# Will this change to a Trainium2 kernel pass its check?

The kernel runs 3 model parts in a row (pythia1b, helium, granmoe) on the 8 cores of one Trainium2 chip. It is written with Tile and Bass and kept as a source tree under src/, which a build step joins into one file. The check builds it, runs it in the instruction-level simulator with the race detector on, and compares the outputs with a reference. The source before the change passes.

## The change

~~~diff
--- a/src/granmoe/finish.py
+++ b/src/granmoe/finish.py
@@ -23,5 +23,7 @@
     k.hold(k.pe, arrival(k, "z"))
     out = k.a.f32(bank, P, 256)
     k.hold(k.dve, add_parts(k, out, k.a["recv_z"]))
-    k.done("dve", k.dve.scalar_tensor_tensor(k.a["g_out"], out, RESIDUAL, k.a["g_rows"], ALU.mult, ALU.add))
+    k.hold(k.dve, k.residual_kept)
+    k.decoded = k.done("dve", k.dve.scalar_tensor_tensor(k.a["g_out"], out, RESIDUAL, k.a["g_rows"], ALU.mult, ALU.add))
+    k.release(bank, k.decoded)
 
--- a/src/schedule.py
+++ b/src/schedule.py
@@ -32,12 +32,12 @@
         section.finish("rows_h1", *k.pieces_h[1])
         section.finish("recv_z", k.part_z)
         section.finish("g_rows", k.residual_kept)
+        section.finish("g_out", k.decoded)
     stored(k, "rows_b", store.prompt_b)
     stored(k, "rows_a", store.prompt_a)
     stored(k, "rows_h0", store.helium_0)
     stored(k, "rows_h1", store.helium_1)
     with k.open("final"):
-        g_finish.rows(k, 0)
         exchange.all_sent(k)
     store.decoded(k)
 def finish_first(k, section):
@@ -142,7 +142,8 @@
     g_finish.residual(k, 7)
     take(rows)
     to_root(k, 1)
-    g_body.warm(k, 4)
+    g_body.warm(k, 3)
+    g_finish.rows(k, 0)
 def to_root(k, n):
     piece = row_transfer(k.a[f"rows_h{n}"][:, :OWN], k.a[f"rows_h{n}"])
     exchange.to_root(k, [exchange.Job(f"rows_h{n}", [piece], k.pieces_h[n], from_root=False)])
~~~

## Review

The diff moves g_finish.rows(k, 0) from the section final to the end of a function near line 145 of src/schedule.py, and adds g_out to a list of finishes near line 35. What do the schedule's sections and the order around the section final look like?

~~~text
$ cat -n src/schedule.py | sed -n '1,80p'
1	from src.common import consts, exchange, store, vectors
2	from src.common.exchange import arrival, row_transfer, sent
3	from src.common.kit import take
4	from src.common.shapes import OWN
5	from src.granmoe import body as g_body
6	from src.granmoe import finish as g_finish
7	from src.granmoe import load as g_load
8	from src.granmoe import prepare
9	from src.granmoe import project
10	from src.helium import body as h_body
11	from src.helium import load as h_load
12	from src.helium import norm as h_norm
13	from src.pythia1b import finish, load, norm, prompt, second
14	def run(k):
15	    with k.open("constants", ends=("pool",)) as section:
16	        consts.emit(k)
17	        section.finish("ones", k.ones_made)
18	        norm.constants(k)
19	        prepare.constants(k)
20	    with k.open("first") as section:
21	        layer_one(k)
22	        finish_first(k, section)
23	    with k.open("middle") as section:
24	        forget_first(k)
25	        layer_two(k)
26	        finish_middle(k, section)
27	    with k.open("second") as section:
28	        forget_middle(k)
29	        layer_three(k, *end_of_layer_two(k))
30	        section.finish("rows_a", k.pieces_a[-1])
31	        section.finish("rows_h0", *k.pieces_h[0])
32	        section.finish("rows_h1", *k.pieces_h[1])
33	        section.finish("recv_z", k.part_z)
34	        section.finish("g_rows", k.residual_kept)
35	    stored(k, "rows_b", store.prompt_b)
36	    stored(k, "rows_a", store.prompt_a)
37	    stored(k, "rows_h0", store.helium_0)
38	    stored(k, "rows_h1", store.helium_1)
39	    with k.open("final"):
40	        g_finish.rows(k, 0)
41	        exchange.all_sent(k)
42	    store.decoded(k)
43	def finish_first(k, section):
44	    section.finish("recv_y", k.scaled)
45	    section.finish_loads("w_gate")
46	    finish_banks(k, section, *range(8))
47	    section.finish("h_sq0", k.square_sums)
48	    section.finish("x w_v w_q w_k h_a h_m w_up", k.up_done)
49	    section.finish("w_o w_down hid_a hid_b mix_t", k.down_done)
50	    section.finish("send_p", k.parts_kept)
51	    section.finish("recv_p fold_tmp own_b", k.folded_b)
52	    section.finish("x_own x_a x_b", k.residual_turned)
53	    section.finish("piece rows_b", k.pieces_b[-1])
54	    section.finish("k_past", k.keys_read)
55	    section.finish("keys_t", k.keys_repeated)
56	    section.finish("f_q f_k f_v", k.weights_folded)
57	    section.finish("y_last", k.kept)
58	    section.finish("g_x g_mix", k.cleared)
59	    section.finish("rows_2", k.small["biases"].now())
60	    section.finish_others(k.up_done)
61	    section.finish_loads("h_up_lo h_up_hi h_down g_wo")
62	def finish_middle(k, section):
63	    section.finish("h_hid h_root h_tmp0 h_tmp1", k.joined[-1])
64	    section.finish("h_down recv_x", k.now("pe"))
65	    finish_banks(k, section, 2, 3, 4, 0)
66	    section.finish("w_gate h_up_lo h_up_hi recv_y", k.gate_up_done)
67	    section.finish("h_sq0", k.root_summed)
68	    section.finish("send_x", k.shared)
69	    section.finish("send_h", k.now("dve"), k.now("act"))
70	    section.finish("recv_z", k.parts_cleared)
71	    section.finish_others(k.gate_up_done)
72	def finish_banks(k, section, *numbers):
73	    for n in numbers:
74	        section.finish(f"bank{n}", *k.banks[n].free)
75	def forget_first(k):
76	    k.residual_turned = k.square_sums = k.cleared = k.keys_repeated = None
77	def forget_middle(k):
78	    k.joined, k.parts_cleared = [None] * len(k.joined), None
79	def stored(k, rows, out, *after):
80	    with k.open(rows) as section:
~~~

These lines show the section second ending with finishes for recv_z and g_rows, four stored sections after it, and then the section final. What stands in the rest of src/schedule.py, above all ahead of the new position of g_finish.rows and in end_of_layer_two?

~~~text
$ cat -n src/schedule.py | sed -n '79,155p'
79	def stored(k, rows, out, *after):
80	    with k.open(rows) as section:
81	        store.rows_landed(k, section, rows, *after)
82	    out(k)
83	def layer_one(k):
84	    for sp_half, act_half in zip(load.prompt(k, 0), load.prompt(k, 1)):
85	        k.stream.load(k.sp, *sp_half)
86	        k.stream.load(k.act, *act_half)
87	    vectors.load_gains(k)
88	    vectors.load_small(k)
89	    k.stream.feed(load.projections(k) + load.up(k) + load.out(k))
90	    vectors.load_own(k)
91	    k.stream.feed(g_load.projections(k) + g_load.keys(k))
92	    prompt.projections(k, prompt.front(k))
93	    k.stream.feed(h_load.gate(k), k.k_filled)
94	    prompt.attention_and_up(k)
95	    k.hold(k.pool, k.softmax_done)
96	    project.clear(k)
97	    second.up_first_half(k, range(2))
98	    second.prepare_on_dve(k)
99	    take(second.down(k, "b", range(16)))
100	    second.send_parts(k, "b")
101	    second.turn_keys(k)
102	    second.up_first_half(k, range(2, 8))
103	    second.gather_half_b(k)
104	    up = h_load.up_low(k)
105	    k.stream.feed(up[:3], sent(k, "part_b"))
106	    k.stream.feed(up[3:], arrival(k, "y"), sent(k, "y"))
107	    k.stream.feed(h_load.up_high(k) + h_load.down(k) + g_load.output(k), k.up_done)
108	    prepare.repeat_keys(k)
109	    project.keep_residual(k)
110	    half_a = second.down(k, "a", range(16))
111	    take(half_a, 6)
112	    k.pieces_b = second.turn_rows(k, "b", k.folded_b)
113	    second.send_rows(k, "b", *k.pieces_b, arrival(k, "y"))
114	    prepare.load_library(k)
115	    for n in range(2):
116	        take(half_a, 2)
117	        h_norm.squares(k, n)
118	    take(half_a)
119	    second.send_parts(k, "a", arrival(k, "y"))
120	    h_norm.scale_input(k)
121	    h_norm.add_squares(k)
122	def layer_two(k):
123	    h_body.gate_and_up(k)
124	    exchange.signal(k, "gated", "recv_h0 recv_h1 rows_h0 rows_h1", k.gate_up_done)
125	    h_body.decoded_parts(k)
126	    exchange.gather(k, "x", k.a["send_x"], k.a["recv_x"], k.shared, arrival(k, "read"))
127	def end_of_layer_two(k):
128	    k.stream.feed(g_load.values(k))
129	    folded_a, sort = finish.fold(k, "a"), prepare.sort_values(k)
130	    take(sort, 3)
131	    take(h_body.down_lane(k, 0))
132	    h_body.send_lane(k, 0)
133	    lane_1 = h_body.down_lane(k, 1)
134	    take(lane_1, 2)
135	    second.rows_a(k, folded_a)
136	    return lane_1, sort
137	def layer_three(k, lane_1, sort):
138	    rows = g_body.decode(k, lane_1, sort)
139	    exchange.to_root(k, [g_finish.parts(k)])
140	    take(rows, 1)
141	    to_root(k, 0)
142	    g_finish.residual(k, 7)
143	    take(rows)
144	    to_root(k, 1)
145	    g_body.warm(k, 4)
146	def to_root(k, n):
147	    piece = row_transfer(k.a[f"rows_h{n}"][:, :OWN], k.a[f"rows_h{n}"])
148	    exchange.to_root(k, [exchange.Job(f"rows_h{n}", [piece], k.pieces_h[n], from_root=False)])
~~~

The first hunk changes src/granmoe/finish.py, which the schedule imports as g_finish. Which bank does rows take, what does it wait for, and where is residual_kept set?

~~~text
$ cat -n src/granmoe/finish.py | sed -n '1,40p'
1	from src.common.exchange import Job, arrival
2	from src.common.fold import add_parts
3	from src.common.kit import ALU
4	from src.common.shapes import P
5	from src.granmoe.config import PADDED, RESIDUAL, SEQS
6	def residual(k, bank):
7	    k.bank(bank)
8	    out = k.a.bf16(bank, P, 2, 128)
9	    for i in range(4):
10	        for j in range(2):
11	            last = k.pe.transpose(out[PADDED * i : PADDED * (i + 1), j, :], k.a["g_x"][:, 2 * i + j, :], k.a["ident"])
12	    k.hold(k.dve, k.done("pe", last))
13	    k.residual_kept = k.done("dve", k.dve.tensor_copy(k.a["g_rows"].rearrange("p (q j) -> p j q", j=2), out))
14	    k.release(bank, k.residual_kept)
15	def parts(k):
16	    transfers = []
17	    for first in (0, 2 * PADDED):
18	        rows = slice(first, first + PADDED + SEQS)
19	        transfers.append((lambda rank, rows=rows: k.a["recv_z"][rows, rank, :], k.a["recv_z"][rows, 0, :]))
20	    return Job("z", transfers, (k.part_z,), from_root=False)
21	def rows(k, bank):
22	    k.bank(bank)
23	    k.hold(k.pe, arrival(k, "z"))
24	    out = k.a.f32(bank, P, 256)
25	    k.hold(k.dve, add_parts(k, out, k.a["recv_z"]))
26	    k.done("dve", k.dve.scalar_tensor_tensor(k.a["g_out"], out, RESIDUAL, k.a["g_rows"], ALU.mult, ALU.add))
~~~

rows takes its bank argument 0, holds pe on arrival z and sums recv_z through add_parts; residual_kept comes from a dve copy out of bank 7. The setting of part_z and the placement of recv_z were not shown. From the hunk's warm call: which banks do decode and warm in the body module use, and what does warm emit?

~~~text
$ cat -n src/granmoe/body.py | sed -n '1,80p'
1	from src.common.kit import take
2	from src.common.warm import warm_wide
3	from src.granmoe import attend, project
4	from src.helium import body as h_body
5	from src.helium import finish as h_finish
6	def decode(k, lane_1, sort):
7	    k.act.preload_act_table_set("natural_log_exp_and_others")
8	    lane_0 = h_finish.fold(k)
9	    squared = project.inputs(k, 6)
10	    take(lane_1, 2)
11	    project.root(k, 5, squared)
12	    project.keep(k, 7, project.products(k, 7))
13	    take(sort)
14	    take(lane_1, 2)
15	    found = attend.top(k, 6, attend.scores(k, 6))
16	    take(lane_1)
17	    h_body.send_lane(k, 1)
18	    powers = attend.powers(k, 6, found)
19	    warm(k, 2)
20	    take(lane_0, 2)
21	    attend.sums(k, (5, 7), powers)
22	    mixed = attend.mix(k, 1)
23	    take(lane_0)
24	    warm(k, 1)
25	    k.part_z = attend.output(k, 6, mixed)
26	    warm(k, 4)
27	    rows = h_finish.rows(k, (2, 3), 5)
28	    take(rows, 1)
29	    return rows
30	def warm(k, count):
31	    warm_wide(k, count, 0, k.a["g_wo"][:, 0, :512])
~~~

The finish module showed tiles g_out, g_rows and recv_z and the name part_z, but no placement. Where in src/ are these tiles placed, read and written, and where are the kernel's bank, release, hold and add_parts defined?

~~~text
$ grep -rnE 'g_out|g_rows|recv_z|part_z|add_parts|def (bank|release|hold|done|now|open|finish|finish_others|all_sent|decoded|rows_landed)\b|residual_kept|\.decoded' src
src/schedule.py:33:        section.finish("recv_z", k.part_z)
src/schedule.py:34:        section.finish("g_rows", k.residual_kept)
src/schedule.py:42:    store.decoded(k)
src/schedule.py:70:    section.finish("recv_z", k.parts_cleared)
src/schedule.py:125:    h_body.decoded_parts(k)
src/common/kit.py:20:    def open(self, name, ends=("pe", "act", "dve")):
src/common/kit.py:22:    def hold(self, engine, *marks):
src/common/kit.py:24:    def done(self, engine, inst):
src/common/kit.py:30:    def now(self, engine):
src/common/kit.py:32:    def bank(self, number):
src/common/kit.py:35:    def release(self, number, *marks):
src/common/order.py:14:    def now(self):
src/common/order.py:25:    def finish(self, names, *marks):
src/common/order.py:28:    def finish_others(self, mark):
src/common/order.py:72:def hold(k, engine, marks):
src/common/fold.py:3:def add_parts(k, out, recv):
src/common/exchange.py:47:def all_sent(k):
src/common/store.py:4:def rows_landed(k, section, rows, *more):
src/common/store.py:18:def decoded(k):
src/common/store.py:20:        (k.act, k.sp)[i // 2].dma_start(out=k.outs[2][:, 256 * i : 256 * i + 256], in_=k.a["g_out"][PADDED * i : PADDED * i + SEQS, :])
src/granmoe/body.py:25:    k.part_z = attend.output(k, 6, mixed)
src/granmoe/plan.py:18:    ("recv_z", "w3", 32768, (P, 8, 256), BF16, "gate_up", "final"),
src/granmoe/plan.py:35:    ("g_rows", "w1", SMALL + 3584, (P, 256), F32, "hdown", "final"),
src/granmoe/plan.py:36:    ("g_out", "w1", SMALL + 4608, (P, 256), BF16, "hdown", "final"),
src/granmoe/finish.py:2:from src.common.fold import add_parts
src/granmoe/finish.py:13:    k.residual_kept = k.done("dve", k.dve.tensor_copy(k.a["g_rows"].rearrange("p (q j) -> p j q", j=2), out))
src/granmoe/finish.py:14:    k.release(bank, k.residual_kept)
src/granmoe/finish.py:19:        transfers.append((lambda rank, rows=rows: k.a["recv_z"][rows, rank, :], k.a["recv_z"][rows, 0, :]))
src/granmoe/finish.py:20:    return Job("z", transfers, (k.part_z,), from_root=False)
src/granmoe/finish.py:25:    k.hold(k.dve, add_parts(k, out, k.a["recv_z"]))
src/granmoe/finish.py:26:    k.done("dve", k.dve.scalar_tensor_tensor(k.a["g_out"], out, RESIDUAL, k.a["g_rows"], ALU.mult, ALU.add))
src/granmoe/prepare.py:39:    k.parts_cleared = k.settle("pool", k.pool.memset(k.a["recv_z"], 0.0))
src/granmoe/attend.py:77:    kept = k.done("act", k.act.copy(k.a["recv_z"][:, 0, :], out))
~~~

The grep placed finish in src/common/order.py at line 25 and hold at line 72, and showed that attend.py line 77 writes recv_z on act. What does section.finish declare for a tile whose mark is earlier than a later reader, as part_z would now be for recv_z?

~~~text
$ cat -n src/common/order.py | sed -n '1,80p'
1	from typing import NamedTuple
2	ENGINES = ("pe", "act", "dve", "pool", "sp")
3	class Mark(NamedTuple):
4	    sem: object
5	    value: int
6	    section: str | None
7	class Count:
8	    def __init__(self, k, name, step=1):
9	        self.k, self.sem, self.step, self.value = k, k.tc.alloc_semaphore(name), step, 0
10	    def mark(self, inst):
11	        inst.then_inc(self.sem, self.step)
12	        self.value += self.step
13	        return self.now()
14	    def now(self):
15	        return Mark(self.sem, self.value, self.k.section.name)
16	class Bank:
17	    def __init__(self, number):
18	        self.number, self.free = number, ()
19	class Past(dict):
20	    def __missing__(self, name):
21	        return None
22	class Section:
23	    def __init__(self, k, name, ends):
24	        self.k, self.name, self.ends, self.finished = k, name, ends, {}
25	    def finish(self, names, *marks):
26	        for name in names.split():
27	            self.finished[name] = marks
28	    def finish_others(self, mark):
29	        rest = [name for name in self.k.a.touched if name not in self.finished and not name.startswith("bank")]
30	        self.finish(" ".join(rest), mark)
31	    def finish_loads(self, names):
32	        for name in names.split():
33	            self.finished[name] = self.k.stream.marks(name)
34	    def __enter__(self):
35	        k = self.k
36	        assert k.section is None
37	        k.section, k.seen = self, {}
38	        for count in k.all_counts():
39	            count.value = 0
40	        for bank in k.banks:
41	            bank.free = ()
42	        k.a.touched.clear()
43	        k.loaded = Past()
44	        self.done = {}
45	        k.tc.no_sync_barrier()
46	        self.critical = k.tc.tile_critical(name=self.name, done=self.done)
47	        self.critical.__enter__()
48	        return self
49	    def __exit__(self, kind, value, trace):
50	        k = self.k
51	        if kind is None:
52	            self.list_done()
53	        k.section = None
54	        stop = self.critical.__exit__(kind, value, trace)
55	        if kind is None:
56	            k.tc.no_sync_barrier()
57	        return stop
58	    def list_done(self):
59	        k = self.k
60	        ends = [k.counts[name].now() for name in self.ends if k.counts[name].value]
61	        lists = {(m.sem, m.value): [] for marks in self.finished.values() for m in marks}
62	        free = {f"bank{b.number}": b.free for b in k.banks}
63	        for name in sorted(k.a.touched):
64	            marks = self.finished.get(name) or free.get(name) or ends
65	            for mark in marks:
66	                assert mark.section == self.name, f"{name}: finished at a mark of section {mark.section}"
67	                lists.setdefault((mark.sem, mark.value), []).append(k.a.whole(name))
68	        for c in k.all_counts():
69	            if c.value:
70	                lists.setdefault((c.sem, c.value), [])
71	        self.done.update(lists)
72	def hold(k, engine, marks):
73	    for mark in marks:
74	        if mark is None:
75	            continue
76	        assert mark.section in (None, k.section.name), f"a mark of section {mark.section} is waited for in {k.section.name}"
77	        key = (id(engine), id(mark.sem))
78	        if k.seen.get(key, 0) < mark.value:
79	            engine.wait_ge(mark.sem, mark.value)
80	            k.seen[key] = mark.value
~~~

The same grep placed open, hold, done, now, bank and release between lines 20 and 35 of src/common/kit.py. What does each do, and what does bank 0 wait on when rows takes it right after warm?

~~~text
$ cat -n src/common/kit.py | sed -n '1,75p'
1	from itertools import islice
2	from concourse import mybir
3	from src.common.order import ENGINES, Bank, Count, Section, hold
4	from src.common.stream import Stream
5	ALU = mybir.AluOpType
6	ACT = mybir.ActivationFunctionType
7	class Kit:
8	    def __init__(self, tc, arena, ins, outs):
9	        self.tc, self.nc, self.a, self.ins, self.outs = tc, tc.nc, arena, ins, outs
10	        self.pe, self.act, self.dve = tc.nc.tensor, tc.nc.scalar, tc.nc.vector
11	        self.pool, self.sp = tc.nc.gpsimd, tc.nc.sync
12	        self.counts = {name: Count(self, "count_" + name) for name in ENGINES}
13	        self.banks = [Bank(b) for b in range(8)]
14	        self.section, self.seen = None, {}
15	        self.stream = Stream(self)
16	        self.small = {name: Count(self, "small_" + name, step=16) for name in ("gains", "trig", "biases", "rest")}
17	        self.loaded, self.ports = {}, {}
18	    def all_counts(self):
19	        return [*self.counts.values(), *self.stream.slots, *self.small.values()]
20	    def open(self, name, ends=("pe", "act", "dve")):
21	        return Section(self, name, ends)
22	    def hold(self, engine, *marks):
23	        hold(self, engine, marks)
24	    def done(self, engine, inst):
25	        return self.counts[engine].mark(inst)
26	    def settle(self, engine, inst):
27	        mark = self.done(engine, inst)
28	        self.hold(getattr(self, engine), mark)
29	        return mark
30	    def now(self, engine):
31	        return self.counts[engine].now()
32	    def bank(self, number):
33	        self.hold(self.pe, *self.banks[number].free)
34	        self.banks[number].free = ()
35	    def release(self, number, *marks):
36	        self.banks[number].free += marks
37	def take(steps, n=99):
38	    for _ in islice(steps, n):
39	        pass
~~~

The grep showed add_parts at line 3 of src/common/fold.py, called by rows on recv_z. Which ranks of recv_z does it read, on which engine, and what mark does it return?

~~~text
$ cat -n src/common/fold.py | sed -n '1,30p'
1	from src.common.kit import ALU
2	from src.common.shapes import CORES, P
3	def add_parts(k, out, recv):
4	    for r in range(CORES):
5	        last = k.pe.matmul(out, k.a["ident"], recv[:, r, :], start=r == 0, stop=r == CORES - 1)
6	    return k.done("pe", last)
7	def sum_parts(k, recv):
8	    width = recv.shape[-1]
9	    tmp = k.a["fold_tmp"][:, :, :width]
10	    pairs = recv.rearrange("p (q r) t -> p q r t", r=2)
11	    k.hold(k.dve, k.now("dve"))
12	    yield k.settle("dve", k.dve.tensor_tensor(tmp, pairs[:, 0], pairs[:, 1], ALU.add))
13	    for q in range(2, CORES // 2):
14	        yield k.settle("dve", k.dve.tensor_tensor(tmp, tmp, pairs[:, q], ALU.add))
15	    yield k.settle("dve", k.dve.tensor_tensor(tmp[:, 0, :], tmp[:, 0, :], tmp[:, 1, :], ALU.add))
16	def to_rows(k, own, pieces, bank, engines, *ready):
17	    n, one = pieces[0][0].stop - pieces[0][0].start, len(set(engines)) == 1
18	    banks = [bank if one else bank + m for m in range(len(pieces))]
19	    for b in set(banks):
20	        k.bank(b)
21	    k.hold(k.pe, *ready)
22	    outs = [k.a.bf16(bank, n, len(pieces), 2, P)[:, m] if one else k.a.bf16(banks[m], n, 2, P) for m in range(len(pieces))]
23	    turned, marks = [], []
24	    for (tokens, _), out in zip(pieces, outs):
25	        for j in range(2):
26	            last = k.pe.transpose(out[:, j, :], own[:, j, tokens], k.a["ident"])
27	        turned.append(k.done("pe", last))
28	    for m, (_, piece) in enumerate(pieces):
29	        on, copy = (k.dve, k.dve.tensor_copy) if engines[m] == "dve" else (k.act, k.act.copy)
30	        k.hold(on, turned[-1 if one else m])
~~~

The grep placed all_sent at line 47 of src/common/exchange.py, from which the schedule also takes to_root, gather, arrival and sent. How does to_root send z, what does arrival z count, and could a wait on pe now block ahead of work that another core needs?

~~~text
$ cat -n src/common/exchange.py | sed -n '1,75p'
1	from typing import NamedTuple
2	from concourse.libnrt import PhysicalAddress
3	from concourse.replica_groups import get_dma_mask_from_physical, logical_to_physical_core_id
4	from src.common.order import Mark
5	from src.common.shapes import CORES, OWN
6	NODE_CORES, ALL_ENGINES = 128, 16
7	class Port:
8	    def __init__(self, k, name):
9	        self.arrived, self.sent = (k.tc.alloc_semaphore(f"{kind}_{name}") for kind in ("arrived", "sent"))
10	        self.total, self.own = 0, k.pool.remote_dma_broadcast_local_sem_inc
11	def _open(k, name, after):
12	    port = k.ports[name] = Port(k, name)
13	    k.hold(k.pool, *after)
14	    return port
15	def _send(k, name, out, in_, after, **pattern):
16	    port = _open(k, name, after)
17	    inst = k.pool.remote_dma_broadcast_einops(out, in_, port.arrived, port.sent, **pattern)
18	    port.total = inst.ins.remote_sem_inc()
19	class Job(NamedTuple):
20	    name: str
21	    transfers: list
22	    after: tuple
23	    from_root: bool = True
24	def to_root(k, jobs):
25	    ports = [Port(k, job.name) for job in jobs]
26	    for port, job in zip(ports, jobs):
27	        senders = range(0 if job.from_root else 1, CORES)
28	        port.total, port.own = sum(_engines(r) for r in senders) * len(job.transfers), ALL_ENGINES * len(job.transfers)
29	        k.ports[job.name] = port
30	    for arm in k.pool.switch_core_id(n=NODE_CORES):
31	        rank = arm.logical % CORES
32	        root = PhysicalAddress.from_phys(logical_to_physical_core_id(arm.logical - rank))
33	        mask = get_dma_mask_from_physical(arm.pa.phys, root.phys)
34	        assert mask.bit_count() == _engines(rank)
35	        for port, job in zip(ports, jobs):
36	            for mark in job.after:
37	                k.pool.wait_ge(mark.sem, mark.value)
38	            sent = 0
39	            if rank or job.from_root:
40	                for to, source in job.transfers:
41	                    k.pool.remote_dma(to(rank), source, port.arrived, port.sent, root.pnc, root.rid, mask)
42	                    sent += _engines(rank)
43	            if rank:
44	                k.pool.sem_inc(port.arrived, port.total)
45	            if sent < port.own:
46	                k.pool.sem_inc(port.sent, port.own - sent)
47	def all_sent(k):
48	    for name in k.ports:
49	        k.hold(k.pool, sent(k, name))
50	def _engines(rank):
51	    return ALL_ENGINES if rank < CORES // 2 else 8
52	def arrival(k, name):
53	    return Mark(k.ports[name].arrived, k.ports[name].total, None)
54	def sent(k, name):
55	    return Mark(k.ports[name].sent, k.ports[name].own, None)
56	def signal(k, name, buffers, *after):
57	    port = _open(k, name, after)
58	    inst = k.pool.remote_sem_update_broadcast(port.arrived, port.sent, release=[k.a[buffer] for buffer in buffers.split()])
59	    port.total = inst.ins.remote_sem_inc()
60	def scatter(k, name, send, recv, *after):
61	    _send(k, name, recv, send, after, rearrange="R p S t -> S p R t")
62	def lane_of(ap, lane):
63	    return ap.rearrange("p (i j) t -> p j i t", j=2)[:, lane]
64	def both_lanes(ap):
65	    return ap.rearrange("p (i j) t -> p i (j t)", j=2)
66	def gather(k, name, mine, every, *after):
67	    _send(k, name, every, mine, after, repeat="R p f -> S p R f")
68	def row_transfer(piece, rows):
69	    return lambda rank: rows[:, rank * OWN : (rank + 1) * OWN], piece
~~~

On rank 0, exchange.py lines 39 to 46 send nothing and add nothing to arrived, so arrival z does not order the core's own recv_z slot; rows holds pe on nothing from part_z. From the act copy at attend.py line 77: which marks does output return, and does it release bank 6 or make pe wait?

~~~text
$ cat -n src/granmoe/attend.py | sed -n '30,90p'
30	    k.release(bank, subtracted)
31	    k.hold(k.act, subtracted)
32	    return k.done("act", k.act.activation(k.a["g_p"], diff, ACT.Exp, scale=SCORE_SCALE))
33	def sums(k, banks, powers):
34	    for bank in banks:
35	        k.bank(bank)
36	    k.hold(k.pe, powers)
37	    p, total, new = k.a["g_p"], k.a.f32(banks[0], P, 48), k.a.f32(banks[1], P, 48)
38	    for lane in range(LANES):
39	        rows = rows_of(lane)
40	        last = k.pe.matmul(total, k.a["ones"][:rows, :], p[:rows, lane, :], start=lane == 0, stop=lane == LANES - 1)
41	    summed = k.done("pe", last)
42	    weighed = k.done("pe", k.pe.matmul(new, k.a["pick_new"], p[: NEW + 1, LANES - 1, :], start=True, stop=True))
43	    tmp = k.a["g_tmp"]
44	    k.hold(k.dve, summed)
45	    k.settle("dve", k.dve.reciprocal(tmp[:, 0, :], total))
46	    k.dve.tensor_tensor(tmp[:, 0, :], tmp[:, 0, :], k.a["parity"].rearrange("p r a g -> p (r a g)"), ALU.mult)
47	    k.hold(k.dve, weighed)
48	    v = k.a["g_v"].unsqueeze(2).broadcast_to([P, SEQS, 2])
49	    both = k.dve.tensor_tensor(tmp[:, 1, :].rearrange("p (t g) -> p t g", g=2), new.rearrange("p (t g) -> p t g", g=2), v, ALU.mult)
50	    ready = k.done("dve", both)
51	    for bank in banks:
52	        k.release(bank, ready)
53	def mix(k, bank):
54	    k.bank(bank)
55	    k.hold(k.pe, *k.values_made)
56	    out, p = k.a.f32(bank, P, 48), k.a["g_p"]
57	    for pair in range(PAIRS):
58	        for lane in range(LANES):
59	            v, weights = k.a["v_past"][:, lane, P * pair : P * (pair + 1)], p[:ROWS, lane, 4 * pair : 4 * pair + 4]
60	            last = k.pe.matmul(out[:, 4 * pair : 4 * pair + 4], v, weights, start=lane == 0, stop=lane == LANES - 1)
61	    tmp = k.a["g_tmp"]
62	    k.hold(k.dve, k.done("pe", last), k.now("dve"))
63	    added = k.settle("dve", k.dve.tensor_tensor(tmp[:, 2, :], tmp[:, 1, :], out, ALU.add))
64	    k.release(bank, added)
65	    mixed = k.a["g_mix"][:, :PAIRS].rearrange("p r a g -> p (r a g)")
66	    return k.done("dve", k.dve.tensor_tensor(mixed, tmp[:, 2, :], tmp[:, 0, :], ALU.mult))
67	def output(k, bank, mixed):
68	    k.bank(bank)
69	    k.hold(k.pe, mixed)
70	    out = k.a.f32(bank, P, 256)
71	    for i in range(4):
72	        for g in range(2):
73	            weights = k.a["g_mix"][:, :, :, g].rearrange("p r a -> p (r a)")
74	            rows, w = out[PADDED * i : PADDED * (i + 1), :], k.a["g_wo"][:, g, 256 * i : 256 * i + 256]
75	            last = k.pe.matmul(rows, weights, w, start=g == 0, stop=g == 1)
76	    k.hold(k.act, k.done("pe", last))
77	    kept = k.done("act", k.act.copy(k.a["recv_z"][:, 0, :], out))
78	    k.release(bank, kept)
79	    return kept
~~~

From body.py lines 26 to 28, warm and h_finish.rows(k, (2, 3), 5) follow part_z on the way to the new place of rows. Does h_finish.rows make pe wait for a mark of act later than part_z?

~~~text
$ cat -n src/helium/finish.py | sed -n '1,70p'
1	from src.common.exchange import arrival
2	from src.common.fold import sum_parts
3	from src.common.kit import ALU
4	from src.common.shapes import CORES, HALF, OWN, P
5	ROWS = 96
6	def _piece(k, n, lane):
7	    return k.a[f"rows_h{n}"][:, :OWN].rearrange("p (q j) -> p j q", j=2)[:, lane, :]
8	def fold(k):
9	    k.hold(k.dve, arrival(k, "part_h0"))
10	    yield from sum_parts(k, k.a["recv_h0"])
11	    own = k.dve.tensor_tensor(k.a["own_h"], k.a["fold_tmp"][:, 0, :HALF], k.a["own_b"][:, 0, :], ALU.add)
12	    k.folded_h = k.done("dve", own)
13	def rows(k, banks, bank):
14	    k.pieces_h = [(), ()]
15	    _sum_and_turn(k, 0, banks[0])
16	    yield
17	    k.bank(bank)
18	    k.hold(k.pe, k.folded_h)
19	    out = k.a.bf16(bank, ROWS, 2, P)
20	    for n in range(2):
21	        last = k.pe.transpose(out[:, n, :], k.a["own_h"][:, ROWS * n : ROWS * (n + 1)], k.a["ident"])
22	    k.hold(k.act, k.done("pe", last))
23	    for n in range(2):
24	        k.pieces_h[n] += (k.done("act", k.act.copy(_piece(k, n, 0), out[:, n, :])),)
25	    k.release(bank, k.pieces_h[1][0])
26	    yield
27	    _sum_and_turn(k, 1, banks[1])
28	    yield
29	def _sum_and_turn(k, n, bank):
30	    k.bank(bank)
31	    k.hold(k.pe, arrival(k, "part_h1"))
32	    out, tokens = k.a.f32(bank, ROWS, P), slice(ROWS * n, ROWS * (n + 1))
33	    k.pe.matmul(out, k.a["own_b"][:, 1, tokens], k.a["ident"], start=True, stop=False, skip_group_check=True)
34	    for r in range(CORES):
35	        last = k.pe.matmul(out, k.a["recv_h1"][:, r, tokens], k.a["ident"], start=False, stop=r == CORES - 1, skip_group_check=True)
36	    k.hold(k.act, k.done("pe", last))
37	    kept = k.done("act", k.act.copy(_piece(k, n, 1), out))
38	    k.pieces_h[n] += (kept,)
39	    k.release(bank, kept)
~~~

helium/finish.py shows pe waiting there for folded_h, the part_h1 arrival and bank marks; act copies release banks 2, 3, 5 and attend.py line 78 releases bank 6, while the later bank calls take 7 and 0. From body.py line 31 and plan.py line 36: does warm_wide or another wait put pe behind part_z, and which tiles share the w1 bytes near g_out?

~~~text
$ grep -rnE 'hold\(k\.pe|pe\.wait|wait_ge|warm_wide|"w1", SMALL \+ (3[5-9]|4)[0-9]+|"w1", [0-9]+, .*(hdown|final)' src
src/common/warm.py:6:def warm_wide(k, count, bank, moving):
src/common/order.py:79:            engine.wait_ge(mark.sem, mark.value)
src/common/vectors.py:43:    k.hold(k.pe, k.small["gains"].now())
src/common/vectors.py:52:    k.hold(k.pe, k.small["biases"].now())
src/common/fold.py:21:    k.hold(k.pe, *ready)
src/common/exchange.py:37:                k.pool.wait_ge(mark.sem, mark.value)
src/pythia1b/spread.py:9:    k.hold(k.pe, k.normed[n])
src/pythia1b/mlp.py:9:    k.hold(k.pe, k.loaded[f"w_up{d // 4}"], k.h_m_ready[d])
src/pythia1b/mlp.py:41:        k.hold(k.pe, k.loaded[name], ready)
src/pythia1b/project.py:11:    k.hold(k.pe, k.h_a_ready[d], k.loaded[f"w_v{d // 8}"])
src/pythia1b/project.py:22:        k.hold(k.pe, k.loaded[f"{name}{d // 8}"])
src/pythia1b/attend.py:9:    k.hold(k.pe, *k.turned, k.q_made[1], k.k_made[1])
src/pythia1b/attend.py:32:    k.hold(k.pe, divided)
src/pythia1b/attend.py:42:    k.hold(k.pe, k.v_ready, copied)
src/granmoe/body.py:2:from src.common.warm import warm_wide
src/granmoe/body.py:31:    warm_wide(k, count, 0, k.a["g_wo"][:, 0, :512])
src/granmoe/project.py:22:    k.hold(k.pe, arrival(k, "x"))
src/granmoe/project.py:33:    k.hold(k.pe, squared)
src/granmoe/project.py:45:    k.hold(k.pe, k.x_ready)
src/granmoe/plan.py:35:    ("g_rows", "w1", SMALL + 3584, (P, 256), F32, "hdown", "final"),
src/granmoe/plan.py:36:    ("g_out", "w1", SMALL + 4608, (P, 256), BF16, "hdown", "final"),
src/granmoe/finish.py:23:    k.hold(k.pe, arrival(k, "z"))
src/granmoe/prepare.py:17:    k.hold(k.pe, k.loaded["k_past"])
src/granmoe/attend.py:9:    k.hold(k.pe, k.q_ready)
src/granmoe/attend.py:13:            k.hold(k.pe, k.key_ready)
src/granmoe/attend.py:36:    k.hold(k.pe, powers)
src/granmoe/attend.py:55:    k.hold(k.pe, *k.values_made)
src/granmoe/attend.py:69:    k.hold(k.pe, mixed)
src/helium/down.py:16:        k.hold(k.pe, k.loaded[f"h_down{f}"], k.joined[f])
src/helium/down.py:25:            k.hold(k.pe, k.loaded[f"h_down{f}"], k.joined[f])
src/helium/norm.py:29:    k.hold(k.pe, k.square_sums)
src/helium/plan.py:22:    ("rows_h0", "w1", 0, (96, 2048), BF16, "hdown", "final"),
src/helium/plan.py:23:    ("rows_h1", "w1", 4096, (96, 2048), BF16, "hdown", "final"),
src/helium/finish.py:18:    k.hold(k.pe, k.folded_h)
src/helium/finish.py:31:    k.hold(k.pe, arrival(k, "part_h1"))
src/helium/gate_up.py:21:            k.hold(k.pe, loaded)
~~~

The grep shows no hold on pe in src/common/warm.py, so the warm call puts no direct hold behind part_z; whether it takes a bank was not shown, but the marks on bank 0 would be older releases. For w1 it showed g_rows from 3584 and g_out from 4608 above SMALL, both hdown to final; the value of SMALL and older tenants there stay unread.

## Verdict

1. The change moves g_finish.rows from the section final into second, before the section boundary that ordered act's write of recv_z with pe's reads.
2. g_rows and g_out: rows holds dve on residual_kept, and g_out is finished at decoded. Closed by the diff.
3. Bank 0: pe runs warm's work and add_parts in order, k.bank(0) waits for its marks, and decoded releases it. The body of warm_wide was not read; likely safe.
4. Engine order: to_root for z and both h jobs is emitted on pool before the new wait on pe, and exchange.py:37 waits for marks already emitted. A deadlock is unlikely.
5. Placement of g_out: g_rows is 128 by 256 F32, 1024 bytes a row, so it ends at 4608, where g_out starts. Older tenants of those bytes were not read; open, with little weight.
6. The local slot weighs most. attend.py:77 has act write recv_z[:, 0, :], and fold.py:5 has pe read rank 0 too. On other ranks exchange.py:37 and 44 put pool's increment of arrived behind part_z. On rank 0, lines 39 to 46 add nothing to arrived; its total comes from ranks 1 to 7, which do not wait for the root's copy.
7. The mark part_z goes to bank 6. Afterwards pe takes banks 2, 5, 7, 3 and 0, and waits for part_h1 and folded_h, older than part_z. No line read orders pe behind the copy, so the root's read races with act's write.

Forecast: data race.

## The check

~~~text
tile_stack_pythia1b_helium_granmoe.py: 42 modules, 1706 lines
E   concourse.bass_interp.WorkerRaceCondition: Worker process crashed during simulation: 1 (exit code 1)
E   Worker 1 raised bass_rust.RaceCondition: Single-core race (core 0)
E   READ(timed_kernel/recv_z_2869) without proper synchronization with prior op WRITE(timed_kernel/recv_z_2869) which is Activation instruction #143, but this READ is only synchronized with Activation instructions through #142.
E   Prior Instruction I-4647 : ACT TensorCopy wait:S[count_pool]>=15 out=[dt.bfloat16@timed_kernel/recv_z_2869_set:[[2048, 128], [1, 256]]] in=[dt.float32@bank6_set:[[512, 128], [1, 256]]]  update:S[count_act]++1 layer=timed_kernel
E   Current Instruction I-6750 :  PE Matmult wait:S[count_pool]>=15 out=[dt.float32@bank0_set:[[512, 128], [1, 256]]] in=[dt.bfloat16@timed_kernel/recv_z_2869_set:[[2048, 128], [1, 256]], dt.bfloat16@timed_kernel/ident_99_set:[[128, 128], [1, 128]]] start_tensor_calc=True stop_tensor_calc=False tile_size=(128, 128) tile_position=(0, 0)  layer=timed_kernel
E   Prior WRITE AP: PhysicalAccessPattern(ap=[[2048, 128], [1, 256]], offset=0, dtype=dt.bfloat16, dynamic_ap_info=None, memref='timed_kernel/recv_z_2869', memsetref='timed_kernel/recv_z_2869_set', shape_register=None, bass_ap=None)
E   Current READ AP: PhysicalAccessPattern(ap=[[2048, 128], [1, 256]], offset=0, dtype=dt.bfloat16, dynamic_ap_info=None, memref='timed_kernel/recv_z_2869', memsetref='timed_kernel/recv_z_2869_set', shape_register=None, bass_ap=None)
E   Shadow view of prior WRITE:2156
E   Shadow view of current READ:2156
E   Prior Instruction Traceback:
E     File "test_sim_stack_pythia1b_helium_granmoe.py", line 1161, in test_tile_stack_pythia1b_helium_granmoe
E       _rtest()
E     File "test_sim_stack_pythia1b_helium_granmoe.py", line 867, in test_tile_stack_pythia1b_helium_granmoe
E       _ret = tile_stack_pythia1b_helium_granmoe_kernel(tc, ins, outs)
E     File "src/main.py:23, in tile_stack_pythia1b_helium_granmoe_kernel
E       schedule__run(k)
E     File "src/schedule.py:29, in schedule__run
E       schedule__layer_three(k, *schedule__end_of_layer_two(k))
E     File "src/schedule.py:138, in schedule__layer_three
E       rows = granmoe_body__decode(k, lane_1, sort)
E     File "src/granmoe/body.py:25, in granmoe_body__decode
E       k.part_z = granmoe_attend__output(k, 6, mixed)
E     File "src/granmoe/attend.py:77, in granmoe_attend__output
E       kept = k.done("act", k.act.copy(k.a["recv_z"][:, 0, :], out))
E   Current Instruction Traceback:
E     File "test_sim_stack_pythia1b_helium_granmoe.py", line 1161, in test_tile_stack_pythia1b_helium_granmoe
E       _rtest()
E     File "test_sim_stack_pythia1b_helium_granmoe.py", line 867, in test_tile_stack_pythia1b_helium_granmoe
E       _ret = tile_stack_pythia1b_helium_granmoe_kernel(tc, ins, outs)
E     File "src/main.py:23, in tile_stack_pythia1b_helium_granmoe_kernel
E       schedule__run(k)
E     File "src/schedule.py:29, in schedule__run
E       schedule__layer_three(k, *schedule__end_of_layer_two(k))
E     File "src/schedule.py:146, in schedule__layer_three
E       granmoe_finish__rows(k, 0)
E     File "src/granmoe/finish.py:25, in granmoe_finish__rows
E       k.hold(k.dve, common_fold__add_parts(k, out, k.a["recv_z"]))
E     File "src/common/fold.py:5, in common_fold__add_parts
E       last = k.pe.matmul(out, k.a["ident"], recv[:, r, :], start=r == 0, stop=r == common_shapes__CORES - 1)
E   caused by RuntimeError: in instruction I-6750: OpDebugInfo(OpDebugInfoData { op_name: None, tensorizer_id: None, filename: Some("tile_stack_pythia1b_helium_granmoe.py"), lineno: Some(896), bass_funcname: Some("common_fold__add_parts"), kernel_name: Some("test_tile_stack_pythia1b_helium_granmoe:timed_kernel"), 
1 failed
~~~

## Finding the cause

The message confirms the race on core 0: act's copy at attend.py:77 is Activation instruction 143, and the pe read from fold.py:5 is ordered only through 142. The diff's new place also leaves recv_z finished at part_z, before that read. Where does lib/concourse/tile.py define tile_critical, which takes the done lists that order.py:71 fills?

~~~text
$ grep -rnE 'tile_critical|\bdone\b' lib/concourse/tile.py
(library or docs, not printed)
~~~

The grep in lib/concourse/tile.py gave docstring lines such as 633, 660 and 2657 but not the definition of tile_critical. From the name in order.py:46, where in the library is its done argument defined?

~~~text
$ grep -rnE 'def tile_critical|tile_critical\(.*done|done=' lib/concourse
(library or docs, not printed)
~~~

The grep pointed to lib/concourse/tile_rust.pyi line 849 for the definition of tile_critical. What does it say of a tile whose done mark comes before its last access in the section?

~~~text
$ cat -n lib/concourse/tile_rust.pyi | sed -n '845,920p'
(library or docs, not printed)
~~~

The stub at tile_rust.pyi lines 849 to 855 gives only the type of done, a map from semaphore and value to access patterns, so what it does with an early mark was not shown and recv_z's finish is left as it is. Does a direct hold of pe on part_z, ahead of add_parts, cure the reported race?

The race detector names a read of recv_z by pe, from fold.py:5, on core 0, not ordered after Activation instruction 143, the act copy at attend.py:77; both patterns have offset 0, so it is rank slot 0. The move of g_finish.rows into layer_three (src/schedule.py:146) took the read into the section that holds the write and dropped the boundary between them. In finish.py pe then waits for arrival z, which rank 0 does not add to: exchange.py:43 and 44 run for a nonzero rank. On core 0 the arrivals thus say nothing of its own copy, and pe is known to be ordered behind act only through instruction 142. Holding pe on part_z, the mark of that copy, supplies the missing order.

~~~diff
--- a/src/granmoe/finish.py
+++ b/src/granmoe/finish.py
@@ -20,7 +20,7 @@
     return Job("z", transfers, (k.part_z,), from_root=False)
 def rows(k, bank):
     k.bank(bank)
-    k.hold(k.pe, arrival(k, "z"))
+    k.hold(k.pe, k.part_z, arrival(k, "z"))
     out = k.a.f32(bank, P, 256)
     k.hold(k.dve, add_parts(k, out, k.a["recv_z"]))
     k.hold(k.dve, k.residual_kept)
~~~

The read of recv_z slot 0 on core 0 will be ordered behind the act copy, and the kernel will likely pass. The remaining doubt is the finish of recv_z at part_z, which comes before the moved read.

~~~text
tile_stack_pythia1b_helium_granmoe.py: 42 modules, 1706 lines
Relative error of output 0 in the simulator: 4.123e-03
Relative error of output 1 in the simulator: 4.884e-03
Relative error of output 2 in the simulator: 4.925e-03
1 passed
~~~

## Why

The change moves g_finish.rows from the section final into layer_three, inside the section second, where src/granmoe/attend.py:77 has act copy into slot 0 of recv_z. There pe reads that slot at src/common/fold.py:5. In src/granmoe/finish.py pe waits for arrival z, but in src/common/exchange.py:43-44 the add to port.arrived runs only for a nonzero rank. The first run ended in a RaceCondition on core 0: the read was synchronized with Activation instructions only through 142, and the copy is 143. Adding k.part_z, the copy's mark, to that hold was the one edit between this failure and the pass.

In these runs, the root's read of its own recv_z slot raced in the copy's section with the arrival z wait but none on part_z, and held with a section boundary or a wait on part_z in between.

Read before the verdict: src/schedule.py:1-80, src/schedule.py:79-155, src/granmoe/finish.py:1-40, src/granmoe/body.py:1-80, src/common/order.py:1-80, src/common/kit.py:1-75, src/common/fold.py:1-30, src/common/exchange.py:1-75, src/granmoe/attend.py:30-90, src/helium/finish.py:1-70.
